# Will this change to a Trainium2 kernel pass its check?

The kernel runs 3 model parts in a row (loftr, wavlm, wan) on the 8 cores of one Trainium2 chip. It is written with Tile and Bass and kept as a source tree under src/, which a build step joins into one file. The check builds it, runs it in the instruction-level simulator with the race detector on, and compares the outputs with a reference. The source before the change passes.

## The change

~~~diff
--- a/src/loftr/front.py
+++ b/src/loftr/front.py
@@ -16,7 +16,7 @@
     s.at["percore"] = s.load(k["percore"][:, :], ins["percore"][bass.ds(me * 128, 128), :], k["percore"])
     for name in ("k", "v", "q"):
         s.tiles(("l", name), t["l_w" + name], ins["loftr_w_" + name])
-        if name == "q":
+        if name == "k":
             s.at["table"] = s.load(k["table"][:, :], ins["table"][:, 128:], k["table"])
     for lane, vectors in ((s.rows, (("g_a", 0), ("b_a", 6))), (s.small, (("g_m", 12), ("b_m", 18)))):
         for name, row in vectors:
--- a/src/schedule.py
+++ b/src/schedule.py
@@ -74,9 +74,6 @@
     wan.spread(h, k, n)
     wan.fold(h, n, range(0, 3))
     wan.keep_warm(h, k, 14)
-    x.after(w["w_xg1"][:, :, :, :])
-    x.gather((n["n_kv2g"][:, :, :, :, :].rearrange("p r t a c -> p r (t a c)"), flat3(n["n_kvs2"][:, :, :, :].rearrange("p t a c -> p t (a c)"))),
-             stream="quiet")
     with s.block(h, "stream_mod", gate=w["w_xg1"]):
         wan_loads.mod_columns(h, s, n, ins, 1)
     wavlm.feed_forward(h, k, w)
@@ -92,10 +89,7 @@
     x.gather((flat(n["n_ng"]), flat3(n["n_wn"])))
     wan.modulation(h, k, n, 1)
     x.gather((n["n_modg1"][:, :].rearrange("p (r c) -> p r c", r=8), n["n_msend1"][:, :]))
-    wan.normal_keys(h, k, n)
-    x.settle("quiet")
-    wan.turn_keys(h, k, n)
-    wan.keep_warm(h, k, 4)
+    wan.keep_warm(h, k, 8)
     with s.block(h, "stream_cq1", gate=n["n_ng"]):
         wan_loads.square(s, n, ins, "cq", range(1, 3))
         wan_loads.square(s, n, ins, "o", range(0, 2))
@@ -107,6 +101,9 @@
         wan_loads.square(s, n, ins, "o", range(2, 4))
     wan.self_attention(h, k, n)
     x.scatter((flat(n["n_recv"]), flat(n["n_send"])))
+    x.gather((n["n_kv2g"][:, :, :, :, :].rearrange("p r t a c -> p r (t a c)"), flat3(n["n_kvs2"][:, :, :, :].rearrange("p t a c -> p t (a c)"))),
+             stream="quiet")
+    x.settle("quiet")
     wan.keep_warm(h, k, 14)
     wan.spread_rest(h, n)
     wan.zeros(h, n)
--- a/src/wan/crosskv.py
+++ b/src/wan/crosskv.py
@@ -47,10 +47,11 @@
     dve.wait(act, norms.rsqrt(h, t["n_r2"][:, :], t["n_r2"][:, :], 1.0 / D, EPS))
     for tt in range(2):
         ins = nc.vector.tensor_scalar(_rows(t, tt), _rows(t, tt), t["n_r2"][:, tt : tt + 1], None, ALU.mult)
-    dve.up(ins)
-def turn_keys(h, k, t, banks):
+    return dve.up(ins)
+def turn_keys(h, k, t, banks, normed):
     nc, pe, act, dve = h.nc, h.pe, h.act, h.dve
     vecs = k["vecs2"]
+    pe.wait(dve, normed)
     act.wait(dve, dve.up(nc.vector.tensor_tensor(t["n_gg"][:, :], vecs[:, G_CQ : G_CQ + 12], vecs[:, G_CK : G_CK + 12], ALU.mult)))
     dve.wait(dve, dve.n)
     for b, bank in enumerate(banks):
--- a/src/wan/layer.py
+++ b/src/wan/layer.py
@@ -25,17 +25,6 @@
         h.pe.holds(*_names(t, "mem", "memT"), k["ident"], *h.bank[0:3])
         h.act.holds(t["n_memT"], h.bank[1])
         h.dve.holds(t["n_memT"], h.bank[0], h.bank[2])
-def normal_keys(h, k, t):
-    with h.section("wan_normal_keys"):
-        crosskv.normal_keys(h, k, t)
-        h.act.holds(*_names(t, "kv2g", "junk", "r2"))
-        h.dve.holds(*_names(t, "kv2g", "r2"))
-def turn_keys(h, k, t):
-    with h.section("wan_turn_keys"):
-        crosskv.turn_keys(h, k, t, h.bank[0:3])
-        h.pe.holds(t["n_kv2g"], k["ident"], *h.bank[0:3])
-        h.act.holds(*_names(t, "gg", "k2T"), h.bank[1])
-        h.dve.holds(*_names(t, "gg", "k2T"), k["vecs2"], h.bank[0], h.bank[2])
 def spread(h, k, t):
     with h.section("wan_spread"):
         mod.slot_bias(h, k, t, h.bank[5], mod.spread(h, t, 0))
@@ -94,15 +83,17 @@
 def token_stages(h, k, t, w):
     with h.section("wan_tokens"):
         x2b = tokens.output(h, k, t, w["w_y"][:, :, :])
-        q = tokens.queries(h, k, t, x2b)
-        cmix = tokens.cross(h, k, t, q)
+        normed = crosskv.normal_keys(h, k, t)
+        tokens.queries(h, k, t, x2b)
+        crosskv.turn_keys(h, k, t, [h.bank[i] for i in (3, 4, 2)], normed)
+        cmix = tokens.cross(h, k, t)
         x3b = tokens.cross_output(h, k, t, cmix)
         tokens.second_norm(h, k, t, x3b)
         h.table(GELU)
         h.pe.holds(*_names(t, "mixB", "bias", "x2b", "sq", "q2p", "k2T", "p2", "pT2", "kv2g", "cmix", "wco0", "wco1", "wco2", "wco3", "x3b"))
         h.pe.holds(k["pick64"], k["ones"], k["ident"], *h.bank)
-        h.act.holds(*_names(t, "x2", "x2b", "sq", "rs", "p2", "neg", "tot", "pT2", "cmix", "x3", "x3b", "c", "n", "mods"), *h.bank)
-        h.dve.holds(*_names(t, "mixB", "x2", "mods", "q2p", "rs", "neg", "tot", "p2", "pT2", "cmix", "x3", "c", "n"), w["w_y"], *h.bank)
+        h.act.holds(*_names(t, "x2", "x2b", "sq", "rs", "p2", "neg", "tot", "pT2", "cmix", "x3", "x3b", "c", "n", "mods", "kv2g", "junk", "r2", "gg", "k2T"), *h.bank)
+        h.dve.holds(*_names(t, "mixB", "x2", "mods", "q2p", "rs", "neg", "tot", "p2", "pT2", "cmix", "x3", "c", "n", "kv2g", "gg", "r2", "k2T"), w["w_y"], k["vecs2"], *h.bank)
 def feed_forward(h, k, t):
     with h.section("wan_ffn"):
         bias = k["vecs2"][:, B_UP : B_UP + 5]
--- a/src/wan/tokens.py
+++ b/src/wan/tokens.py
@@ -56,7 +56,6 @@
             kk = 6 * b + i
             ins = nc.tensor.matmul(total, lhsT=k["ones"][:, :], rhs=t["n_sq"][:, kk, :], start=kk == 0, stop=kk == KT - 1)
     act.wait(pe, pe.up(ins))
-    filler(h, k, h.bank[3])(4)
     scale = norms.rsqrt(h, t["n_rs"][:, :], total, 1.0 / D, EPS, factor=math.log(SCALE))
     dve.wait(act, scale)
     rs = t["n_rs"][:, :].unsqueeze(1).unsqueeze(1).to_broadcast([128, 3, 2, N])
@@ -64,10 +63,11 @@
         out = t["n_q2p"][:, 3 * b : 3 * b + 3, 0:4:3, :]
         ins = nc.vector.tensor_tensor(out, bank[:, 0:384].rearrange("p (a e n) -> p a e n", e=2, n=N), rs, ALU.mult)
     return dve.up(ins)
-def cross(h, k, t, q):
+def cross(h, k, t):
     have = []
     nc, pe, act, dve = h.nc, h.pe, h.act, h.dve
-    pe.wait(dve, q)
+    pe.wait(dve, dve.n)
+    pe.wait(act, act.n)
     def score(pair, out):
         for hh in range(2):
             ins = nc.tensor.matmul(
~~~

## Review

The change moves the quiet gather of n_kv2g past the self attention, merges the key norm and key turn into wan_tokens, and moves the table load. What is the present order of stages in src/schedule.py, and what stands around the gather's old place?

~~~text
$ cat -n src/schedule.py | sed -n '1,80p'
1	from src.common import consts
2	from src.common.arena import Arena, BF16
3	from src.common.exchange import ROWS, Exchange
4	from src.common.lanes import Hands, Lane
5	from src.common.root import Rows
6	from src.common.stream import Stream
7	from src.loftr import front as loftr_front
8	from src.loftr import layer as loftr
9	from src.loftr import plan as loftr_plan
10	from src.loftr.config import NA, NB
11	from src.wan import layer as wan
12	from src.wan import loads as wan_loads
13	from src.wan import plan as wan_plan
14	from src.wavlm import layer as wavlm
15	from src.wavlm import plan as wavlm_plan
16	from src.wavlm import qkv as wavlm_loads
17	from src.wavlm.exchange import window
18	def flat(t, pattern="p a b c -> p a (b c)"):
19	    return t[:, :, :, :].rearrange(pattern)
20	def flat3(t):
21	    return t[:, :, :].rearrange("p a b -> p (a b)")
22	def run(tc, ins, outs):
23	    nc = tc.nc
24	    arena = Arena(nc)
25	    h = Hands(tc)
26	    s = Stream(tc)
27	    x = Exchange(tc)
28	    s.small, s.rows, s.late, s.bias = (Lane(tc, None, n) for n in ("small", "rows", "late", "bias"))
29	    k = arena.plan(consts.ROWS)
30	    l, w, n = arena.plan(loftr_plan.ROWS), arena.plan(wavlm_plan.ROWS), arena.plan(wan_plan.ROWS)
31	    ins = {name: v[:] for name, v in ins.items()}
32	    ins["table"] = nc.inline_tensor(consts.table_data(), name="table_in")[:, :]
33	    ins["percore"] = nc.inline_tensor(consts.per_core_data().reshape(8 * 128, consts.PER_CORE), name="percore_in")[:, :]
34	    y0, y1 = Rows(nc, "y0_all", NA + NB, BF16), Rows(nc, "y1_all", NA, BF16)
35	    loftr.opening(h, s, k, l, ins)
36	    with s.block(h, "stream_loftr", small=[s.late]):
37	        wan_loads.mem_rows(s, n, ins)
38	        wan_loads.cross_columns(s, n, ins)
39	        wan_loads.bias_rows(s.late, nc.sync, n, ins)
40	    wavlm.zeros(h, k, w)
41	    x.scatter((l["l_got"][:, :], l["l_send"][:, :]), pattern=ROWS)
42	    with s.block(h, "stream_loftr_o", gate=l["l_got"]):
43	        loftr_front.later_loads(s, l, ins, ("o",))
44	    loftr.queries(h, k, l)
45	    loftr.prefix(h, k, l)
46	    x.scatter((l["l_pab"][:, :], l["l_pre"][:, :]), pattern=ROWS)
47	    loftr.inside(h, k, l)
48	    wan.mem_columns(h, k, n)
49	    with s.block(h, "stream_wavlm", gate=l["l_pab"], small=[s.late, s.bias]):
50	        loftr_front.later_loads(s, l, ins, ("mup", "mdown"))
51	        wavlm_loads.bias_loads(s.bias, nc.sync, w, ins)
52	        wavlm_loads.loads(s, w, ins, ("k", "v", "q"))
53	        wavlm_loads.small_loads(h, s.late, nc.sync, k, w, ins)
54	        wan_loads.vector_rows(h, s.late, nc.sync, k["rows2"], ins)
55	    loftr.closing(h, k, l, n)
56	    loftr.feed_forward(h, k, l)
57	    wavlm.project(h, s, k, w, l["l_y"], l["l_y"][:, :, 0:NA])
58	    window(x, w)
59	    loftr.rows_out(h, k, l)
60	    wan.keep_warm(h, k, 16)
61	    with s.block(h, "stream_raw", gate=w["w_vn"], small=[s.late]):
62	        wavlm_loads.loads(s, w, ins, ("o",))
63	        wan_loads.mod_columns(h, s, n, ins, 0)
64	        wavlm_loads.ffn_loads(s, w, ins)
65	        wan_loads.slot_columns(h, s, n, ins)
66	        wan_loads.late_small(h, s.late, nc.sync, n, ins)
67	    wavlm.attention(h, k, w)
68	    wavlm.vector_table(h, k, w)
69	    wan.cond(h, k, n)
70	    wan.modulation(h, k, n, 0)
71	    x.gather((n["n_modg0"][:, :].rearrange("p (r c) -> p r c", r=8), n["n_msend0"][:, :]))
72	    wavlm.close_attention(h, k, w, l["l_y"], l["l_y"][:, :, 0:NA])
73	    x.gather(*((flat(w[f"w_xg{c}"]), flat3(w[f"w_nb{c}"])) for c in range(2)))
74	    wan.spread(h, k, n)
75	    wan.fold(h, n, range(0, 3))
76	    wan.keep_warm(h, k, 14)
77	    x.after(w["w_xg1"][:, :, :, :])
78	    x.gather((n["n_kv2g"][:, :, :, :, :].rearrange("p r t a c -> p r (t a c)"), flat3(n["n_kvs2"][:, :, :, :].rearrange("p t a c -> p t (a c)"))),
79	             stream="quiet")
80	    with s.block(h, "stream_mod", gate=w["w_xg1"]):
~~~

Lines 71 to 80 of src/schedule.py showed the old quiet gather after x.after on w_xg1, with stream_mod gated by w_xg1. Which stages follow, up to the end of the schedule, and where do the cross keys and scatters stand?

~~~text
$ cat -n src/schedule.py | sed -n '80,150p'
80	    with s.block(h, "stream_mod", gate=w["w_xg1"]):
81	        wan_loads.mod_columns(h, s, n, ins, 1)
82	    wavlm.feed_forward(h, k, w)
83	    x.scatter(*((flat(w[f"w_parts{c}"]), flat(w[f"w_part{c}"])) for c in range(2)))
84	    wan.rope_tables(h, k, n)
85	    wan.fold(h, n, range(3, 6))
86	    wan.keep_warm(h, k, 8)
87	    with s.block(h, "stream_cq3", gate=w["w_parts1"]):
88	        wan_loads.square(s, n, ins, "cq", range(3, 4))
89	        wan_loads.square(s, n, ins, "cq", range(0, 1))
90	    wavlm.finish(h, k, w)
91	    wan.input_norm(h, k, n, w)
92	    x.gather((flat(n["n_ng"]), flat3(n["n_wn"])))
93	    wan.modulation(h, k, n, 1)
94	    x.gather((n["n_modg1"][:, :].rearrange("p (r c) -> p r c", r=8), n["n_msend1"][:, :]))
95	    wan.normal_keys(h, k, n)
96	    x.settle("quiet")
97	    wan.turn_keys(h, k, n)
98	    wan.keep_warm(h, k, 4)
99	    with s.block(h, "stream_cq1", gate=n["n_ng"]):
100	        wan_loads.square(s, n, ins, "cq", range(1, 3))
101	        wan_loads.square(s, n, ins, "o", range(0, 2))
102	    wan.queries_keys(h, k, n)
103	    x.gather((n["n_sg"][:, :], n["n_srow"][:, :]), pattern="R p f -> S (R p) f")
104	    wan.values_rope(h, k, n)
105	    wan.keep_warm(h, k, 6, bank=5)
106	    with s.block(h, "stream_co", gate=n["n_sg"]):
107	        wan_loads.square(s, n, ins, "o", range(2, 4))
108	    wan.self_attention(h, k, n)
109	    x.scatter((flat(n["n_recv"]), flat(n["n_send"])))
110	    wan.keep_warm(h, k, 14)
111	    wan.spread_rest(h, n)
112	    wan.zeros(h, n)
113	    wavlm.rows_out(h, k, w)
114	    with s.block(h, "stream_last", gate=n["n_recv"]):
115	        wan_loads.square(s, n, ins, "co", range(0, 4))
116	    wan.token_stages(h, k, n, w)
117	    with s.block(h, "stream_ffn", small=[s.bias]):
118	        wan_loads.feed_forward(s, n, ins)
119	        for rows in (y0, y1):
120	            rows.clear(s.bias, nc.sync, n["n_zero"])
121	    x.gather(*((flat(n[f"n_hg{c}"]), flat3(n[f"n_h3{c}"])) for c in range(4)))
122	    x.after(n["n_hg3"][:, :, :, :])
123	    y0.send(x, l["l_ynat"])
124	    y1.send(x, w["w_ynat"])
125	    gate = nc.sync.keepalive_nop([nc.sync.lower_ap(n["n_hg3"][:, :, :, :])])
126	    with tc.issue_after(gate.ins):
127	        y0.store(nc.sync, outs[0][0 : 8 * NA, :], 0, NA)
128	        y0.store(nc.sync, outs[0][8 * NA :, :], NA, NB)
129	        y1.store(nc.sync, outs[1][:, :])
130	    wan.keep_warm(h, k, 12)
131	    x.settle_all()
132	    wan.feed_forward(h, k, n)
133	    x.scatter(*((flat(n[f"n_parts{c}"]), flat(n[f"n_part{c}"])) for c in range(4)))
134	    wan.finish(h, k, n)
135	    yall = [n[f"n_yall{b}"] for b in range(2)]
136	    x.direct([y[:, :, :] for y in yall], lambda rank: [(y[:, rank, :], n[f"n_ynat{b}"][:, :]) for b, y in enumerate(yall)],
137	             lambda rank: [0], "root")
138	    x.settle_all()
139	    for b, y in enumerate(yall):
140	        dst = outs[2][:, b * 768 : b * 768 + 768].rearrange("(r p) f -> p r f", p=NA)
141	        (nc.sync, nc.scalar)[b].dma_start(out=dst, in_=y[:, :, :])
~~~

The schedule puts the quiet gather's new place after the scatter of n_recv (line 109), before stream_last, and its line 3 imports Exchange from src/common/exchange.py. How do gather, after, settle and the streams order transfers and count semaphores there?

~~~text
$ cat -n src/common/exchange.py | sed -n '1,60p'
1	from contextlib import ExitStack
2	from src.common.direct import send_all
3	ALL = [list(range(8))]
4	RING = 8
5	STREAMS = 3
6	GATHER, SCATTER, ROWS = "R p f -> S p R f", "R p S f -> S p R f", "R (S p) f -> S (R p) f"
7	class Exchange:
8	    def __init__(self, tc):
9	        self.tc, self.last, self.open, self.taken, self.turn = tc, None, {}, 0, 0
10	    def settle_all(self):
11	        for stream in list(self.open):
12	            self.settle(stream)
13	    def settle(self, stream):
14	        if stream in self.open:
15	            cc, slot, count, sources, _ = self.open.pop(stream)
16	            cc.wait_inc(slot, count, acquire_for_writing=sources, block_collective=True)
17	    def _take(self, slots, stream):
18	        self.settle(stream)
19	        self.taken += slots
20	        for other in [o for o, sends in self.open.items() if self.taken - sends[-1] > RING]:
21	            self.settle(other)
22	    def _sends(self, pairs, stream=None, **how):
23	        tc = self.tc
24	        if stream is None:
25	            stream = self.turn % STREAMS
26	            self.turn += 1
27	        with ExitStack() as stack:
28	            if self.last is not None:
29	                stack.enter_context(tc.issue_after(self.last))
30	            self._take(len(pairs) + 1, stream)
31	            outs = [dst for dst, _ in pairs]
32	            cc = stack.enter_context(tc.collective(replica_groups=ALL, shared_outs=outs, sems=len(pairs) + 1, stream=stream))
33	            *slots, sent = cc.sems
34	            incs = [
35	                cc.remote_dma_broadcast_einops(dst, src, remote_sem=got, local_sem=sent, **how)
36	                for got, (dst, src) in zip(slots, pairs)
37	            ]
38	            for got, inc, (dst, _) in zip(slots, incs, pairs):
39	                cc.wait_inc(got, inc, acquire=[dst])
40	            own = tc.nc.gpsimd.remote_dma_broadcast_local_sem_inc * len(pairs)
41	            self.open[stream] = (cc, sent, own, [src for _, src in pairs], self.taken - len(pairs) - 1)
42	            self.last = cc.last_trigger.ins
43	    def gather(self, *pairs, pattern=GATHER, stream=None):
44	        self._sends(pairs, stream=stream, repeat=pattern)
45	    def scatter(self, *pairs, pattern=SCATTER):
46	        self._sends(pairs, rearrange=pattern)
47	    def after(self, arrived):
48	        pool = self.tc.nc.gpsimd
49	        with self.tc.issue_after(self.last):
50	            gate = pool.keepalive_nop([pool.lower_ap(arrived)])
51	        self.last = gate.ins
52	    def direct(self, outs, parcels, targets, stream):
53	        tc = self.tc
54	        with ExitStack() as stack:
55	            if self.last is not None:
56	                stack.enter_context(tc.issue_after(self.last))
57	            self._take(len(outs) + 1, stream)
58	            cc = stack.enter_context(tc.collective(
59	                replica_groups=ALL, shared_outs=outs, sems=len(outs) + 1, stream=stream, alternate_barrier_sems=True))
60	            send_all(tc, cc, parcels, targets, outs)
~~~

Lines 4 to 42 of src/common/exchange.py showed a ring of 8 slots, streams taken in turn or given by the caller, a wait_inc on each got slot with acquire of the destination, and settle waiting on the sent slot. Where are n_kv2g, n_kvs2, n_junk, n_r2, n_gg and n_k2T placed, and which tiles lie on the same bytes?

~~~text
$ cat -n src/wan/plan.py | sed -n '1,78p'
1	from src.common.arena import BF16, F32
2	ROWS = [
3	    ("n_wmod0", [128, 12, 384], BF16, "W1", 36864),
4	    ("n_wmod1", [128, 12, 768], BF16, "W1", 46080),
5	    *((f"n_wo{q}", [128, 3, 1536], BF16, "W1", 9216 * q) for q in range(4)),
6	    *((f"n_wcq{q}", [128, 3, 1536], BF16, "W1", 36864 + 9216 * q) for q in range(4)),
7	    *((f"n_wco{q}", [128, 3, 1536], BF16, "W2", 9216 * q) for q in range(4)),
8	    ("n_wup", [128, 12, 560], BF16, "W1", 0),
9	    ("n_wdown", [112, 5, 1536], BF16, "W1", 13440),
10	    *((f"n_hg{c}", [128, 8, 3, 64], BF16, "W1", 36864 + 3072 * c) for c in range(4)),
11	    *((f"n_part{c}", [128, 8, 3, 64], BF16, "W1", 49152 + 3072 * c) for c in range(4)),
12	    *((f"n_parts{c}", [128, 8, 3, 64], BF16, "W1", 61440 + 3072 * c) for c in range(4)),
13	    ("n_raw", [128, 12, 3, 256], BF16, "W1", 0),
14	    ("n_wckv", [128, 12, 384], BF16, "WM", 18432),
15	    ("n_wf", [128, 6, 6, 128], BF16, "WF", 0),
16	    ("n_mem", [128, 2, 1536], BF16, "W2", 36864),
17	    ("n_memT", [128, 12, 256], BF16, "W2", 27648),
18	    ("n_junk", [128, 1536], BF16, "AC", 33472),
19	    ("n_junk32", [128, 2, 3, 128], F32, "W2", 30720),
20	    ("n_kvs2", [128, 2, 2, 192], BF16, "WM", 12288),
21	    ("n_kv2g", [128, 8, 2, 2, 192], BF16, "WM", 0),
22	    ("n_k2T", [128, 12, 256], BF16, "WM", 12288),
23	    ("n_modg0", [128, 24], F32, "CK", 15456),
24	    ("n_modg1", [128, 48], F32, "CK", 15552),
25	    ("n_mods", [128, 72], F32, "CK", 15744),
26	    ("n_sc", [128, 12], BF16, "CK", 16032),
27	    ("n_mod0", [128, 12], BF16, "CK", 16064),
28	    ("n_bslot", [128, 8], F32, "CK", 16096),
29	    ("n_btmp", [128, 6], F32, "CK", 16320),
30	    ("n_msend0", [128, 3], F32, "CK", 16160),
31	    ("n_msend1", [128, 6], F32, "CK", 16192),
32	    ("n_gg", [128, 12], F32, "CK", 16224),
33	    ("n_r2", [128, 2], F32, "CK", 16288),
34	    ("n_bias", [12, 4, 128], BF16, "CK", 7264),
35	    ("n_bckv", [1, 384], BF16, "CK", 5152),
36	    ("n_wn", [128, 6, 64], BF16, "AC", 29888),
37	    ("n_ng", [128, 8, 6, 64], BF16, "W2", 18432),
38	    ("n_csn", [128, 12, 64], BF16, "W1", 64512),
39	    ("n_dup", [128, 12, 128], BF16, "W2", 24576),
40	    ("n_cs", [128, 2, 768], BF16, "WM", 24576),
41	    ("n_kq", [128, 1792], BF16, "AC", 0),
42	    ("n_rot", [128, 1792], BF16, "AC", 3584),
43	    ("n_sqr", [128, 2, 512], BF16, "AC", 7168),
44	    ("n_t1", [128, 2, 512], BF16, "AC", 9216),
45	    ("n_t2", [128, 2, 512], BF16, "AC", 33472),
46	    ("n_rk", [128, 512], F32, "AC", 11264),
47	    ("n_p", [128, 3, 512], BF16, "AC", 13312),
48	    ("n_v", [128, 4, 256], BF16, "AC", 16384),
49	    ("n_pT", [128, 4, 768], BF16, "WM", 18432),
50	    ("n_srow", [1, 1024], BF16, "AC", 25280),
51	    ("n_sg", [8, 1024], BF16, "AC", 31424),
52	    ("n_neg", [128, 6], F32, "AC", 23296),
53	    ("n_tot", [128, 6], F32, "AC", 23328),
54	    ("n_rq", [128, 6], F32, "AC", 23360),
55	    ("n_send", [128, 8, 2, 64], BF16, "AC", 18432),
56	    ("n_recv", [128, 8, 2, 64], BF16, "AC", 20480),
57	    ("n_mixB", [128, 4, 64], BF16, "AC", 22784),
58	    ("n_x2", [128, 12, 64], F32, "W2", 36864),
59	    ("n_x2b", [128, 12, 64], BF16, "W2", 39936),
60	    ("n_x3", [128, 12, 64], F32, "W2", 41472),
61	    ("n_x3b", [128, 12, 64], BF16, "W2", 44544),
62	    ("n_q2p", [128, 6, 4, 64], BF16, "AC", 0),
63	    ("n_p2", [128, 6, 256], BF16, "AC", 3072),
64	    ("n_pT2", [128, 12, 128], BF16, "AC", 6144),
65	    ("n_cmix", [128, 12, 64], BF16, "AC", 9216),
66	    ("n_c", [128, 12, 64], F32, "AC", 10752),
67	    ("n_sq", [128, 12, 64], BF16, "AC", 13824),
68	    ("n_n", [128, 12, 64], BF16, "AC", 15360),
69	    *((f"n_h3{c}", [128, 3, 64], BF16, "AC", 16896 + 384 * c) for c in range(4)),
70	    ("n_rs", [128, 64], F32, "AC", 22528),
71	    ("n_hid", [112, 5, 512], BF16, "WM", 18432),
72	    ("n_y", [128, 12, 64], BF16, "AC", 0),
73	    ("n_zero", [128, 768], BF16, "AC", 33472),
74	    ("n_ynat0", [64, 768], BF16, "AC", 3072),
75	    ("n_ynat1", [64, 768], BF16, "AC", 4608),
76	    ("n_yall0", [64, 8, 768], BF16, "WM", 0),
77	    ("n_yall1", [64, 8, 768], BF16, "AC", 6144),
78	]
~~~

Lines 18 and 73 of src/wan/plan.py place n_junk and n_zero both at offset 33472 of region AC, and lines 20 and 22 place n_kvs2 and n_k2T both at WM 12288. What does src/common/root.py read in Rows.clear from n_zero, and how is it ordered?

~~~text
$ cat -n src/common/root.py | sed -n '1,14p'
1	class Rows:
2	    def __init__(self, nc, name, rows, dtype):
3	        self.nc, self.rows = nc, rows
4	        self.all = nc.dram_tensor(name, [8, rows, 768], dtype)
5	    def clear(self, lane, engine, zero):
6	        dst = self.all[:, :, :].rearrange("r p f -> (r p f)").rearrange("(a b f) -> a b f", a=128, f=768)
7	        src = zero[:, :].unsqueeze(1).to_broadcast([128, self.rows * 8 // 128, 768])
8	        lane.up(engine.dma_start(out=dst, in_=src), 16)
9	        lane.holds(self.all, zero)
10	    def send(self, x, src):
11	        x.direct([self.all[:, :, :]], lambda rank: [(self.all[rank, :, :], src[:, :])], lambda rank: [0], "root")
12	    def store(self, engine, out, first=0, rows=None):
13	        rows = rows or self.rows
14	        engine.dma_start(out=out.rearrange("(r p) f -> r p f", p=rows), in_=self.all[:, first : first + rows, :])
~~~

src/common/root.py lines 5 to 9 make the clear read n_zero by DMA in stream_ffn, after wan_tokens. What do the functions normal_keys, turn_keys and their helpers in src/wan/crosskv.py write, read and wait for?

~~~text
$ cat -n src/wan/crosskv.py | sed -n '1,74p'
1	import math
2	from concourse import mybir
3	from src.common import norms
4	from src.wan.config import D, EPS, G_CK, G_CQ
5	ALU, ACT = mybir.AluOpType, mybir.ActivationFunctionType
6	BF16 = mybir.dt.bfloat16
7	def turn_mem(h, k, t, banks):
8	    nc, pe, act, dve = h.nc, h.pe, h.act, h.dve
9	    for b, bank in enumerate(banks):
10	        view = bank[:, :].bitcast(BF16)
11	        for i in range(4):
12	            for tt in range(2):
13	                at = i * 256 + tt * 128
14	                src = t["n_mem"][:, tt, (b * 4 + i) * 128 : (b * 4 + i) * 128 + 128]
15	                ins = nc.tensor.transpose(view[:, at : at + 128], src, k["ident"][:, :])
16	        turned = pe.up(ins)
17	        lane, copy = (act, nc.scalar.copy) if b % 2 else (dve, nc.vector.tensor_copy)
18	        lane.wait(pe, turned)
19	        have = lane.up(copy(t["n_memT"][:, b * 4 : b * 4 + 4, :], view.rearrange("p (k r) -> p k r", r=256)))
20	        pe.wait(lane, have)
21	def project(h, k, t, banks):
22	    nc, pe = h.nc, h.pe
23	    counts = []
24	    for tt, bank in enumerate(banks):
25	        out = bank[:, 0:384]
26	        nc.tensor.matmul(out, lhsT=k["ones"][0:1, :], rhs=t["n_bckv"][0:1, :], start=True, stop=False)
27	        for kk in range(12):
28	            ins = nc.tensor.matmul(out, lhsT=t["n_memT"][:, kk, tt * 128 : tt * 128 + 128], rhs=t["n_wckv"][:, kk, :], start=False, stop=kk == 11)
29	        counts.append(pe.up(ins))
30	    return counts
31	def store(h, t, banks, counts):
32	    nc, act, dve = h.nc, h.act, h.dve
33	    for tt, bank in enumerate(banks):
34	        lane, copy = (act, nc.scalar.copy) if tt else (dve, nc.vector.tensor_copy)
35	        lane.wait(h.pe, counts[tt])
36	        lane.holds(t["n_kvs2"], at=lane.up(copy(t["n_kvs2"][:, tt, :, :], bank[:, 0:384].rearrange("p (a c) -> p a c", a=2))))
37	def pieces(head):
38	    core, at = divmod(head * 128, 192)
39	    return [(core, at, 128, 0)] if at <= 64 else [(core, at, 64, 0), (core + 1, 0, 64, 64)]
40	def _rows(t, tt):
41	    return t["n_kv2g"][:, :, tt, 0, :]
42	def normal_keys(h, k, t):
43	    nc, act, dve = h.nc, h.act, h.dve
44	    for tt in range(2):
45	        junk = t["n_junk"][:, :].rearrange("p (r c) -> p r c", r=8)
46	        act.then(nc.scalar.activation(junk, _rows(t, tt), ACT.Square, accum_out=t["n_r2"][:, tt : tt + 1]))
47	    dve.wait(act, norms.rsqrt(h, t["n_r2"][:, :], t["n_r2"][:, :], 1.0 / D, EPS))
48	    for tt in range(2):
49	        ins = nc.vector.tensor_scalar(_rows(t, tt), _rows(t, tt), t["n_r2"][:, tt : tt + 1], None, ALU.mult)
50	    dve.up(ins)
51	def turn_keys(h, k, t, banks):
52	    nc, pe, act, dve = h.nc, h.pe, h.act, h.dve
53	    vecs = k["vecs2"]
54	    act.wait(dve, dve.up(nc.vector.tensor_tensor(t["n_gg"][:, :], vecs[:, G_CQ : G_CQ + 12], vecs[:, G_CK : G_CK + 12], ALU.mult)))
55	    dve.wait(dve, dve.n)
56	    for b, bank in enumerate(banks):
57	        view = bank[:, :].bitcast(BF16)
58	        for i in range(4):
59	            head = b * 4 + i
60	            for tt in range(2):
61	                for core, c, width, row in pieces(head):
62	                    out = view[row : row + width, i * 256 + tt * 128 : i * 256 + tt * 128 + 128]
63	                    ins = nc.tensor.transpose(out, _rows(t, tt)[:, core, c : c + width], k["ident"][:, :])
64	        turned = pe.up(ins)
65	        lane = act if b % 2 else dve
66	        lane.wait(pe, turned)
67	        for i in range(4):
68	            head = b * 4 + i
69	            out, src, g = t["n_k2T"][:, head, :], view[:, i * 256 : i * 256 + 256], t["n_gg"][:, head : head + 1]
70	            if lane is act:
71	                ins = nc.scalar.activation(out, src, ACT.Copy, scale=g)
72	            else:
73	                ins = nc.vector.tensor_scalar(out, src, g, None, ALU.mult)
74	        lane.up(ins)
~~~

src/wan/crosskv.py lines 43 to 50 write all 3072 bytes of n_junk on ScalarE. What banks, waits and tiles do the stages of src/wan/tokens.py use around queries and cross?

~~~text
$ cat -n src/wan/tokens.py | sed -n '1,80p'
1	import math
2	from concourse import mybir
3	from src.common import attend, matmul, norms
4	from src.common.warm import filler
5	from src.wan.crosskv import pieces
6	from src.wan.config import D, EPS, GATE1, KT, N, SCALE, SCALE2, SHIFT2
7	ALU, ACT = mybir.AluOpType, mybir.ActivationFunctionType
8	def tiles(bank, n=N):
9	    return bank[:, 0 : 6 * n].rearrange("p (k n) -> p k n", n=n)
10	def quarters(t, name):
11	    return lambda k: t[f"n_w{name}{k // 3}"][:, k % 3, :]
12	def gated(h, t, *, banks, done, gate, base, out, at=0):
13	    nc, dve = h.nc, h.dve
14	    counts = []
15	    for b, bank in enumerate(banks):
16	        cols = slice(at + 6 * b, at + 6 * b + 6)
17	        dve.wait(h.pe, done[b])
18	        dve.then(nc.vector.tensor_tensor(
19	            t[out][:, cols, :], tiles(bank), t["n_mods"][:, gate + 6 * b : gate + 6 * b + 6].unsqueeze(2).to_broadcast([128, 6, N]), ALU.mult))
20	        counts.append(dve.up(nc.vector.tensor_tensor(t[out][:, cols, :], t[out][:, cols, :], base(b), ALU.add)))
21	    return counts
22	def halves(wait, counts):
23	    return [lambda c=c: wait(c) for c in counts]
24	def output(h, k, t, y):
25	    nc, pe, act, dve = h.nc, h.pe, h.act, h.dve
26	    recv = t["n_recv"]
27	    pairs = recv[:, :, :, :].rearrange("p (j e) a n -> p j e a n", e=2)
28	    mixB = dve.up(nc.vector.tensor_tensor(t["n_mixB"][:, :, :], pairs[:, :, 0, 1, :], pairs[:, :, 1, 1, :], ALU.add))
29	    def mix(head):
30	        j, i = divmod(head, 3)
31	        return t["n_mixB"][:, j, :] if i == 1 else recv[:, 2 * j + i // 2, 0, :]
32	    done = matmul.square(
33	        h, banks=h.bank[2:4], w=quarters(t, "o"), x=mix, bias=t["n_bias"][:, 0, :], pick=k["pick64"],
34	        ready=[lambda: pe.wait(dve, mixB), lambda: None])
35	    pe.holds(*(t[f"n_wo{q}"] for q in range(4)), t["n_recv"], at=done[1])
36	    filler(h, k, h.bank[5])(3)
37	    x2 = gated(h, t, banks=h.bank[2:4], done=done, gate=GATE1, base=lambda b: y, out="n_x2")
38	    counts = []
39	    for b in range(2):
40	        act.wait(dve, x2[b])
41	        counts.append(act.up(nc.scalar.copy(t["n_x2b"][:, 6 * b : 6 * b + 6, :], t["n_x2"][:, 6 * b : 6 * b + 6, :])))
42	    return counts
43	def queries(h, k, t, x2b):
44	    nc, pe, act, dve = h.nc, h.pe, h.act, h.dve
45	    banks = h.bank[5:7]
46	    done = matmul.square(
47	        h, banks=banks, w=quarters(t, "cq"), x=t["n_x2b"], bias=t["n_bias"][:, 1, :], pick=k["pick64"],
48	        ready=halves(lambda c: pe.wait(act, c), x2b))
49	    pe.holds(*(t[f"n_wcq{q}"] for q in range(4)), at=done[1])
50	    total = h.bank[7][:, 0:N]
51	    for b, bank in enumerate(banks):
52	        act.wait(pe, done[b])
53	        sq = act.up(nc.scalar.activation(t["n_sq"][:, 6 * b : 6 * b + 6, :], tiles(bank), ACT.Square))
54	        pe.wait(act, sq)
55	        for i in range(6):
56	            kk = 6 * b + i
57	            ins = nc.tensor.matmul(total, lhsT=k["ones"][:, :], rhs=t["n_sq"][:, kk, :], start=kk == 0, stop=kk == KT - 1)
58	    act.wait(pe, pe.up(ins))
59	    filler(h, k, h.bank[3])(4)
60	    scale = norms.rsqrt(h, t["n_rs"][:, :], total, 1.0 / D, EPS, factor=math.log(SCALE))
61	    dve.wait(act, scale)
62	    rs = t["n_rs"][:, :].unsqueeze(1).unsqueeze(1).to_broadcast([128, 3, 2, N])
63	    for b, bank in enumerate(banks):
64	        out = t["n_q2p"][:, 3 * b : 3 * b + 3, 0:4:3, :]
65	        ins = nc.vector.tensor_tensor(out, bank[:, 0:384].rearrange("p (a e n) -> p a e n", e=2, n=N), rs, ALU.mult)
66	    return dve.up(ins)
67	def cross(h, k, t, q):
68	    have = []
69	    nc, pe, act, dve = h.nc, h.pe, h.act, h.dve
70	    pe.wait(dve, q)
71	    def score(pair, out):
72	        for hh in range(2):
73	            ins = nc.tensor.matmul(
74	                out, lhsT=t["n_q2p"][:, pair, 2 * hh : 2 * hh + 2, :], rhs=t["n_k2T"][:, 2 * pair + hh, :],
75	                start=hh == 0, stop=hh == 1, skip_group_check=True,
76	            )
77	        return ins
78	    done = attend.weights(
79	        h, k, score=score, banks=h.bank[0:3], p=t["n_p2"], pT=t["n_pT2"], neg=t["n_neg"], total=t["n_tot"], turn_banks=h.bank[3:5],
80	        fill=filler(h, k, h.bank[7]),
~~~

src/wan/tokens.py lines 12 to 79 give banks 5 to 7 to queries (and bank 3 to its filler, line 59), banks 0 to 2 and 3 to 4 to cross, and the output stage banks 2 and 3 read by VectorE. Still open is n_zero, overwritten by n_junk before its DMA reader. How do the libraries treat a read of bytes last written under another tensor's name?

~~~text
$ grep -rnE 'another tensor|other tensor'"'"'s|last written by|stale read|belongs to another|overwritten by|was overwritten|clobber' lib/concourse
(library or docs, not printed)
~~~

The grep pointed to lib/concourse/bass_interp_rust.pyi line 462, on reads of unwritten bytes or of another tensor's. What does lib/concourse/bass_interp_rust.pyi near line 462 say of the raising check?

~~~text
$ cat -n lib/concourse/bass_interp_rust.pyi | sed -n '440,475p'
(library or docs, not printed)
~~~

Lines 461 to 465 state that the check, on by default, raises when a read meets unwritten bytes or bytes that another tensor wrote last. Which lines of docs/ state that tensors at overlapping addresses are ordered?

~~~text
$ grep -rnE 'overlap.*(address|bytes|tensor)|alloc_sbuf_tensor_at|another tensor|stale' docs
(library or docs, not printed)
~~~

The docs grep pointed to docs/trainium-docs/programming-models/02-tile.md line 154 on aliases: what order does it give?

~~~text
$ cat -n docs/trainium-docs/programming-models/02-tile.md | sed -n '140,172p'
(library or docs, not printed)
~~~

Lines 149 to 154 of the page: for a section with done=, tensors that alloc_sbuf_tensor_at put on shared bytes under different names count as aliases (not one whose SBTensorHandle the kernel builds itself), and Tile orders accesses to them in the code around such a section and where its body begins or ends. The clear then likely waits for the n_junk write, yet order alone does not restore zeros. Which lines of src/ name n_zero or n_junk, or write "zero" into that tile, so that a second fill after wan_tokens would show?

~~~text
$ grep -rnE 'n_zero|n_junk"|"junk"|"zero"|wan\.zeros' src
src/wan/layer.py:31:        h.act.holds(*_names(t, "kv2g", "junk", "r2"))
src/wan/layer.py:90:    with h.section("wan_zeros"):
src/wan/layer.py:91:        h.nc.gpsimd.memset(t["n_zero"][:, :], 0.0)
src/wan/layer.py:93:        h.pool.holds(t["n_q2p"], t["n_zero"])
src/wan/crosskv.py:45:        junk = t["n_junk"][:, :].rearrange("p (r c) -> p r c", r=8)
src/wan/plan.py:18:    ("n_junk", [128, 1536], BF16, "AC", 33472),
src/wan/plan.py:73:    ("n_zero", [128, 768], BF16, "AC", 33472),
src/schedule.py:112:    wan.zeros(h, n)
src/schedule.py:120:            rows.clear(s.bias, nc.sync, n["n_zero"])
~~~

The grep over src/ showed one fill of n_zero, at src/wan/layer.py line 91, and one reader, the clear at src/schedule.py line 120. Does the check stop at that DMA read, as the n_junk overwrite suggests?

## Verdict

1. The change moves the key norm into wan_tokens, the quiet gather behind the n_recv scatter, and the table load forward.
2. Weighs most: n_junk (src/wan/plan.py line 18) and n_zero (line 73) both start at AC 33472. Before, normal_keys (src/schedule.py line 95) wrote n_junk before wan.zeros (line 112) filled n_zero. Now crosskv.py line 46 writes n_junk, 1536 x 2 = 3072 bytes, after that only fill and before src/schedule.py line 120 reads n_zero (768 x 2 = 1536 bytes) by DMA. By the alias rule above this is likely not a race, but the bytes are n_junk's. bass_interp_rust.pyi lines 461 to 465: such a read raises by default. It likely fires.
3. Banks 3, 4, 2: PE waits for normed, which follows the VectorE reads of banks 2 and 3; cross waits for dve.n and act.n. Closed.
4. n_k2T over n_kvs2 (both WM 12288): settle("quiet") still precedes wan_tokens and acquires the source (exchange.py line 16). Closed.
5. A cycle of waits through the later gather: settle names the slot of this gather's own sends (exchange.py lines 15, 16 and 41), and no line read makes it wait on wan_tokens. The library's barrier code was not opened, so this is open; a deadlock is less likely.

Forecast: bad read.

## The check

~~~text
tile_stack_loftr_wavlm_wan.py: 40 modules, 2068 lines
E   concourse.bass_interp.WorkerFailure: Worker process crashed during simulation: 1 (exit code 1), 2 (exit code 1), 3 (exit code 1), 4 (exit code 1), 5 (exit code 1), 6 (exit code 1), 7 (exit code 1), 8 (exit code 1)
E   Worker 1 raised RuntimeError: Attempt to read data for sbuf tensor timed_kernel/n_zero_274 (id: 187) accessed memory that's potentially conflicting with
E     - timed_kernel/n_junk_216 (debug: Some(OpDebugInfo(OpDebugInfoData { op_name: None, tensorizer_id: None, filename: Some("tile_stack_loftr_wavlm_wan.py"), lineno: Some(25), bass_funcname: Some("common_arena__Arena.place"), kernel_name: Some("test_tile_stack_loftr_wavlm_wan:timed_kernel"), 
E    [len(self.mem_ids) = 191]
E   caused by RuntimeError: in instruction I-4790: OpDebugInfo(OpDebugInfoData { op_name: None, tensorizer_id: None, filename: Some("tile_stack_loftr_wavlm_wan.py"), lineno: Some(178), bass_funcname: Some("common_root__Rows.clear"), kernel_name: Some("test_tile_stack_loftr_wavlm_wan:timed_kernel"), 
E   (The other workers' errors are in this exception's `raised`, and on stderr.)
1 failed
~~~

## Finding the cause

The check stopped as the review named: a read of n_zero in Rows.clear met bytes of n_junk. Lines 18 and 73 of src/wan/plan.py give the shared start; AC 35008 to 38080 lies past n_zero's end. Does the kernel pass with n_junk placed there?

The message names a read of n_zero in Rows.clear (src/common/root.py) that met bytes last written through n_junk. src/wan/plan.py places both at AC 33472: n_zero covers 768 x 2 = 1536 bytes, to 35008, and n_junk covers 1536 x 2 = 3072 bytes, to 36544. In the changed schedule wan.zeros fills n_zero first, then wan_tokens calls crosskv.normal_keys, whose Square activation writes n_junk over those zeros, and then stream_ffn reads n_zero to clear y0_all and y1_all. No second fill of n_zero stands between. The call to crosskv.normal_keys added to token_stages in src/wan/layer.py set it off: before the change the key norm ran ahead of wan.zeros, so the fill came last.

~~~diff
--- a/src/wan/plan.py
+++ b/src/wan/plan.py
@@ -15,7 +15,7 @@
     ("n_wf", [128, 6, 6, 128], BF16, "WF", 0),
     ("n_mem", [128, 2, 1536], BF16, "W2", 36864),
     ("n_memT", [128, 12, 256], BF16, "W2", 27648),
-    ("n_junk", [128, 1536], BF16, "AC", 33472),
+    ("n_junk", [128, 1536], BF16, "AC", 35008),
     ("n_junk32", [128, 2, 3, 128], F32, "W2", 30720),
     ("n_kvs2", [128, 2, 2, 192], BF16, "WM", 12288),
     ("n_kv2g", [128, 8, 2, 2, 192], BF16, "WM", 0),
~~~

The kernel likely passes. n_junk then spans AC 35008 to 38080, inside the region's 38912 bytes and behind n_zero. Its other overlaps there, n_t2, w_nb1, w_hid and l_x1, belong to stages that the schedule places before wan_tokens.

~~~text
tile_stack_loftr_wavlm_wan.py: 40 modules, 2068 lines
Relative error of output 0 in the simulator: 3.018e-03
Relative error of output 1 in the simulator: 8.434e-03
Relative error of output 2 in the simulator: 8.074e-03
1 passed
~~~

## Why

In src/wan/plan.py, n_junk and n_zero both began at AC 33472, so n_junk's 3072 bytes covered n_zero's 1536. The change moved crosskv.normal_keys, which writes n_junk, into token_stages; src/schedule.py calls that after wan.zeros, which fills n_zero, and before stream_ffn, where Rows.clear in src/common/root.py reads it. The run of the changed kernel stopped at that read, naming n_zero as the tile read and n_junk as the conflicting one. Moving n_junk to AC 35008, the one edit of the fix, made the check pass with the new order kept. In these runs the clear's read failed where n_junk was written over n_zero's bytes between fill and read, and held where the fill followed that write, as before the change, or where the two tiles lay apart.

Read before the verdict: src/schedule.py:1-80, src/schedule.py:80-150, src/common/exchange.py:1-60, src/wan/plan.py:1-78, src/common/root.py:1-14, src/wan/crosskv.py:1-74, src/wan/tokens.py:1-80, lib/concourse/bass_interp_rust.pyi:440-475, docs/trainium-docs/programming-models/02-tile.md:140-172.
